# Will this change to a Trainium2 kernel pass its check?

The kernel runs 3 model parts in a row (beit, dsv2, gptneo) on the 8 cores of one Trainium2 chip. It is written with Tile and Bass and kept as a source tree under src/, which a build step joins into one file. The check builds it, runs it in the instruction-level simulator with the race detector on, and compares the outputs with a reference. The source before the change passes.

## The change

~~~diff
--- a/src/beit/config.py
+++ b/src/beit/config.py
@@ -1,4 +1,4 @@
-from src.common.types import WAY8
+from src.common.types import SHARE, WAY8
 T, D, FF = 512, 1024, 4096 // 8
 HEADS, DH = 2, 64
 KT, TT, MT = D // 128, T // 128, FF // 128
@@ -8,6 +8,10 @@
 SPAN = 1023 - 127
 ORDER = (1, 2, 3, 0)
 GROUPS = ((1, 4), (0, 1))
+def place(t):
+    g = next(g for g, (first, last) in enumerate(GROUPS) if first <= t < last)
+    at = (t - GROUPS[g][0]) * SHARE
+    return g, slice(at, at + SHARE)
 SPEC = {
     "beit_w_q": (None, WAY8), "beit_w_k": (None, WAY8), "beit_w_v": (None, WAY8),
     "beit_b_q": (WAY8,), "beit_b_k": (WAY8,), "beit_pos_bias": (WAY8, None),
--- a/src/beit/ffn.py
+++ b/src/beit/ffn.py
@@ -1,20 +1,20 @@
-from src.beit.config import D, GROUPS, KT, MT
+from src.beit.config import D, KT, MT, place
 from src.common.banks import WIDE
 from src.common.matmul import accumulate
-from src.common.types import ACT, SHARE
+from src.common.types import ACT
 def run(env, t):
     up(env, t)
     yield
     down(env, t)
 def up(env, t):
     nc, sb, hid = env.nc, env.sb, env.sb[f"beit.hid{t % 2}"]
-    group = next(g for g, (first, last) in enumerate(GROUPS) if first <= t < last)
-    acts, at = sb[f"beit.h2T_all{group}"], (t - GROUPS[group][0]) * SHARE
+    group, own = place(t)
+    acts = sb[f"beit.h2T_all{group}"]
     for pair in range(0, MT, 2):
         ps = env.ps.take(WIDE, (2, 128))
         for i in (0, 1):
             cols = slice((pair + i) * 128, (pair + i + 1) * 128)
-            accumulate(nc, ps[:, i, :], [(sb["beit.w_up"][:, j, cols], acts[:, :, j, at : at + SHARE]) for j in range(KT)])
+            accumulate(nc, ps[:, i, :], [(sb["beit.w_up"][:, j, cols], acts[:, :, j, own]) for j in range(KT)])
         for i in (0, 1):
             env.marks[f"beit.up{t}"] = nc.scalar.activation(hid[:, pair + i, :], ps[:, i, :], ACT.Gelu_apprx_tanh, bias=env.vec("beit.b_up", pair + i))
 def down(env, t):
--- a/src/beit/finish.py
+++ b/src/beit/finish.py
@@ -1,4 +1,4 @@
-from src.beit.config import D, KT, OWN, TT
+from src.beit.config import D, GROUPS, KT, OWN, TT, place
 from src.common import reduce
 from src.common.banks import TURN
 from src.common.types import ALU, BF, F32, SHARE
@@ -7,12 +7,14 @@
     ps = reduce.columns(env, sb["beit.parts"][:, t], KT)
     y = env.small.tile([128, KT, SHARE], F32, name="y")
     nc.vector.tensor_tensor(y[:], ps[:], env.vec.spread("beit.ls_m", SHARE), ALU.mult)
-    nc.vector.tensor_tensor(sb["beit.yT"][:, t], y[:], sb["beit.base_m"][:, :, t * SHARE : (t + 1) * SHARE], ALU.add)
+    group, own = place(t)
+    nc.vector.tensor_tensor(sb[f"beit.yT{group}"][:, :, own], y[:], sb["beit.base_m"][:, :, t * SHARE : (t + 1) * SHARE], ALU.add)
     yield
 def output(env):
     nc, sb = env.nc, env.sb
     flat, rows = sb["beit.y_flat"], sb["beit.y_rows"]
-    nc.vector.tensor_copy(flat[:].rearrange("p j (a t) -> p a j t", a=TT), sb["beit.yT"][:])
+    for group, (first, last) in enumerate(GROUPS):
+        nc.vector.tensor_copy(flat[:, :, first * SHARE : last * SHARE], sb[f"beit.yT{group}"][:])
     ps = env.ps.take(TURN, (D,), BF, OWN)
     for j in range(KT):
         nc.tensor.transpose(ps[:, j * 128 : (j + 1) * 128], flat[:, j, :], env.k["eye"])
--- a/src/beit/norm.py
+++ b/src/beit/norm.py
@@ -5,8 +5,10 @@
 def run(env):
     nc, sb = env.nc, env.sb
     for t in range(TT):
-        ((mean, rstd),) = norms.rows_mean_rstd(env, [sb[f"beit.in{t}"]], D, EPS)
-        nc.vector.tensor_scalar(sb[f"beit.xn{t}"][:], sb[f"beit.in{t}"][:], mean, rstd, ALU.subtract, ALU.mult)
+        x, xn = sb[f"beit.in{t}"], sb[f"beit.xn{t}"]
+        last = t == TT - 1
+        mean, rstd = norms.rows_mean_rstd_act(env, x[:], xn[:], D, EPS) if last else norms.rows_mean_rstd(env, x, D, EPS)
+        nc.vector.tensor_scalar(xn[:], x[:], mean, rstd, ALU.subtract, ALU.mult)
     env.vec.turn("beit")
     for j in range(KT):
         ps = env.ps.take(TURN, (T,), BF)
--- a/src/beit/plan.py
+++ b/src/beit/plan.py
@@ -27,23 +27,21 @@
     *(Buf(f"beit.hid{i}", (MT, 128), BF, "beit.ffn", "dsv2.hand") for i in range(2)),
     Buf("beit.w_down", (MT, D), BF, "start", "dsv2.hand"),
     Buf("beit.part", (TT, D), BF, "beit.ffn", "dsv2.hand"),
-    Buf("beit.yT", (TT, KT, SHARE), BF, "beit.ffn", "dsv2.norm"),
+    *(Buf(f"beit.yT{g}", (KT, (b - a) * SHARE), BF, "beit.ffn", "dsv2.norm") for g, (a, b) in enumerate(GROUPS)),
     Buf("beit.y_flat", (KT, OWN), BF, "dsv2.norm", "dsv2.norm"),
     Buf("beit.y_rows", (D,), BF, "dsv2.norm", "neo.cache", OWN),
     Buf("beit.mix_all", (TT, 128), BF, "beit.qkv", "dsv2.hand"),
     *(Buf(f"beit.h2T_all{g}", (8, KT, (b - a) * SHARE), BF, "beit.qkv", "dsv2.hand") for g, (a, b) in enumerate(GROUPS)),
     Buf("beit.parts", (TT, D), BF, "beit.qkv", "dsv2.hand"),
 ]
-PROBES = tuple(f"probe{i}" for i in range(4))
-BUFS += [Buf(n, (8, 16), BF, "beit.qkv", "beit.attention") for n in PROBES]
-LANDING = (*PROBES, "beit.mix_all", "beit.h2T_all0", "beit.h2T_all1", "beit.parts")
+LANDING = ("beit.mix_all", "beit.h2T_all0", "beit.h2T_all1", "beit.parts")
 def loads(env):
     ins = env.ins
     whole = lambda tile: tile[:]
     blocks = lambda ap: ap.rearrange("(j p) n -> p j n", p=128)
     out = [Load(f"beit.in{t}", whole, ins["beit_x"][t * 128 : (t + 1) * 128, :], ("sync", "scalar")[t % 2]) for t in range(TT)]
-    out += vectors.loads("beit", VECTORS, ins, "scalar")
     out += [Load(f"beit.w_{n}", whole, blocks(ins[f"beit_w_{n}"][:, :])) for n in "qkv"]
+    out += vectors.loads("beit", VECTORS, ins)
     out.append(Load("beit.bias", whole, windows(ins["beit_pos_bias"])))
     out.append(Load("beit.w_o", whole, blocks(ins["beit_w_o"][:, :])))
     out.append(Load("beit.w_up", whole, blocks(ins["beit_w_up"][:, :])))
--- a/src/common/exchange.py
+++ b/src/common/exchange.py
@@ -10,11 +10,6 @@
         with self.tc.high_priority():
             inc = self.handle.remote_dma_broadcast_einops(dst, src, remote_sem=sem, **pattern)
         return self.handle.wait_inc(sem, inc, acquire=[dst])
-    def probe(self, dst, src):
-        sem = self.handle.sems[self.next]
-        self.next += 1
-        inc = self.handle.remote_dma_broadcast_einops(dst, src, remote_sem=sem, repeat="R p t -> S p R t")
-        return self.handle.wait_inc(sem, inc, acquire=[dst], block_collective=True)
     def gather(self, dst, src, pattern):
         return self._send(dst, src, repeat=pattern)
     def swap(self, dst, src, pattern):
--- a/src/common/norms.py
+++ b/src/common/norms.py
@@ -7,16 +7,21 @@
     env.nc.scalar.activation(out[:], v, ACT.Ln, bias=eps, scale=scale)
     env.nc.scalar.activation(out[:], out[:], ACT.Exp, scale=-0.5)
     return out
-def rows_mean_rstd(env, tiles, width, eps):
+def rows_mean_rstd(env, x, width, eps):
     nc, n = env.nc, width // CHUNK
-    both = env.small.tile([128, len(tiles), 2], F32, name="both")
-    for i, x in enumerate(tiles):
-        parts = env.small.tile([128, n, 6], F32, name="parts")
-        for c in range(n):
-            nc.vector.bn_stats(out=parts[:, c, :], in_=x[:, c * CHUNK : (c + 1) * CHUNK])
-        nc.vector.bn_aggr(out=both[:, i, :], in_=parts[:])
-    r = rsqrt(env, both[:, :, 1], (len(tiles),), eps=eps)
-    return [(both[:, i, 0:1], r[:, i : i + 1]) for i in range(len(tiles))]
+    both, parts = env.small.tile([128, 2], F32, name="both"), env.small.tile([128, n, 6], F32, name="parts")
+    for c in range(n):
+        nc.vector.bn_stats(out=parts[:, c, :], in_=x[:, c * CHUNK : (c + 1) * CHUNK])
+    nc.vector.bn_aggr(out=both[:], in_=parts[:])
+    return both[:, 0:1], rsqrt(env, both[:, 1:2], (1,), eps=eps)[:]
+def rows_mean_rstd_act(env, x, junk, width, eps):
+    nc = env.nc
+    total, mean, minus, square = (env.small.tile([128, 1], F32, name=f"act_{n}") for n in ("total", "mean", "minus", "square"))
+    nc.scalar.activation(junk, x, ACT.Identity, accum_out=total[:])
+    nc.vector.tensor_scalar(mean[:], total[:], 1.0 / width, None, ALU.mult)
+    nc.vector.tensor_scalar(minus[:], total[:], -1.0 / width, None, ALU.mult)
+    nc.scalar.activation(junk, x, ACT.Square, bias=minus[:], accum_out=square[:])
+    return mean[:], rsqrt(env, square[:], (1,), 1.0 / width, eps)[:]
 def column_sums(env, x):
     _, blocks, n = x.shape
     ps = env.ps.take(SMALL, (n,))
--- a/src/common/stream.py
+++ b/src/common/stream.py
@@ -2,7 +2,7 @@
 from src.common.order import after
 RING = 64
 PIECE = 1024
-LIMIT, SMALL = 1 << 20, 1 << 16
+LIMIT, SMALL = 3 << 20, 1 << 16
 class Load(NamedTuple):
     buf: str
     dst: object
--- a/src/dsv2/hand.py
+++ b/src/dsv2/hand.py
@@ -1,50 +1,50 @@
 from src.common import norms
 from src.common.banks import SMALL, TURN
 from src.common.matmul import accumulate
-from src.common.types import ALU, BF, F32, SHARE
-from src.dsv2.config import EPS, HALF, KH, KL, LORA, ROPE
+from src.common.types import ALU, BF, F32
+from src.dsv2.config import EPS, HALF, KH, KL, LORA, OWN, ROPE
 KEY, NORM = KL, KL + 1
 BLOCKS = KL + 3
-def run(env, a):
+def run(env):
     nc, sb, w = env.nc, env.sb, env.sb["dsv2.w_kv"]
-    y, out = sb["beit.yT"][:, a + 1], sb["dsv2.latT_own"][:, a]
-    over = lambda t, n: t.unsqueeze(1).to_broadcast([128, n, SHARE])
-    env.ex.gather(sb["dsv2.hT"][:, a], y, "R p j t -> S p R j t")
-    h = env.small.tile([128, 2, KH, SHARE], BF, name="gained")
+    y, out = sb["beit.yT0"], sb["dsv2.latT_own"]
+    over = lambda t, n: t.unsqueeze(1).to_broadcast([128, n, OWN])
+    env.ex.gather(sb["dsv2.hT"][:], y[:], "R p j t -> S p R j t")
+    h = env.work.tile([128, 2, KH, OWN], BF, name="gained")
     for half in (0, 1):
-        gain = env.vec("dsv2.g_a")[:, half * KH : (half + 1) * KH].unsqueeze(2).to_broadcast([128, KH, SHARE])
-        nc.vector.tensor_tensor(h[:, half], y, gain, ALU.mult)
-    squares = norms.squares(env, y)
+        gain = env.vec("dsv2.g_a")[:, half * KH : (half + 1) * KH].unsqueeze(2).to_broadcast([128, KH, OWN])
+        nc.vector.tensor_tensor(h[:, half], y[:], gain, ALU.mult)
+    squares = norms.squares(env, y[:])
     yield
-    ps = env.ps.take(TURN, (KL + 1, SHARE))
+    ps = env.ps.take(TURN, (KL + 1, OWN))
     product = lambda out, cols: accumulate(nc, out, [(w[:, half, j, cols], h[:, half, j, :]) for half in (0, 1) for j in range(KH)])
     for m in range(KL):
         product(ps[:, m, :], slice(m * 128, (m + 1) * 128))
     product(ps[:ROPE, KEY, :], slice(LORA, LORA + ROPE))
-    v = env.small.tile([128, 2, SHARE], F32, name="both_v")
+    v = env.small.tile([128, 2, OWN], F32, name="both_v")
     nc.vector.tensor_scalar(v[:, 0], norms.column_sums(env, squares), 1.0 / HALF, EPS, ALU.mult, ALU.add)
     squares = norms.squares(env, ps[:, :KL])
-    key = env.small.tile([128, SHARE], BF, name="key")
+    key = env.small.tile([128, OWN], BF, name="key")
     nc.vector.tensor_copy(key[:ROPE], ps[:ROPE, KEY, :])
     yield
-    mean = env.small.tile([128, SHARE], F32, name="mean_lat")
+    mean = env.small.tile([128, OWN], F32, name="mean_lat")
     nc.vector.tensor_scalar(mean[:], norms.column_sums(env, squares), 1.0 / LORA, None, ALU.mult)
     nc.vector.scalar_tensor_tensor(v[:, 1], v[:, 0], EPS, mean[:], ALU.mult, ALU.add)
-    r = norms.rsqrt(env, v[:], (2, SHARE))
-    lat = env.small.tile([128, KL, SHARE], F32, name="lat")
+    r = norms.rsqrt(env, v[:], (2, OWN))
+    lat = env.work.tile([128, KL, OWN], F32, name="lat")
     nc.vector.tensor_tensor(lat[:], ps[:, :KL], over(r[:, 1], KL), ALU.mult)
-    nc.vector.tensor_tensor(out[:, :KL], lat[:], env.vec.spread("dsv2.g_c", SHARE), ALU.mult)
-    turn_key(env, out[:, KEY], key, r[:, 0], a)
+    nc.vector.tensor_tensor(out[:, :KL], lat[:], env.vec.spread("dsv2.g_c", OWN), ALU.mult)
+    turn_key(env, out[:, KEY], key, r[:, 0])
     nc.vector.tensor_copy(out[:, NORM], r[:, 0])
     nc.vector.tensor_tensor(out[:, NORM + 1], r[:, 0], out[:, NORM], ALU.subtract)
-    env.ex.gather(sb["dsv2.latT"][:, a], out, "R p j t -> S p R j t")
-def turn_key(env, out, key, r, a):
-    nc, own = env.nc, slice(a * SHARE, (a + 1) * SHARE)
-    ps = env.ps.take(SMALL, (2, SHARE))
-    turn = env.small.tile([128, 2, SHARE], F32, name="turn")
+    env.ex.gather(sb["dsv2.latT"][:], out[:], "R p j t -> S p R j t")
+def turn_key(env, out, key, r):
+    nc = env.nc
+    ps = env.ps.take(SMALL, (2, OWN))
+    turn = env.small.tile([128, 2, OWN], F32, name="turn")
     for i, (table, angles) in enumerate((("twin", "cos"), ("twin_turn", "sin"))):
         nc.tensor.matmul(ps[:, i, :], lhsT=env.k[table][:ROPE], rhs=key[:ROPE], start=True, stop=True)
-        nc.vector.tensor_tensor(turn[:, i], ps[:, i], env.sb[f"dsv2.{angles}_ownT"][:, own], ALU.mult)
+        nc.vector.tensor_tensor(turn[:, i], ps[:, i], env.sb[f"dsv2.{angles}_ownT"][:], ALU.mult)
     nc.vector.tensor_tensor(turn[:, 0], turn[:, 0], turn[:, 1], ALU.add)
     nc.vector.tensor_tensor(out, turn[:, 0], r, ALU.mult)
 
--- a/src/dsv2/lift.py
+++ b/src/dsv2/lift.py
@@ -1,19 +1,24 @@
 from src.common.banks import WIDE
 from src.common.matmul import accumulate
-from src.dsv2.config import DV, HEADS, KL
+from src.common.types import SHARE
+from src.dsv2.config import DV, HEADS, KL, T, TT
 from src.dsv2.hand import KEY
-def run(env, a):
-    nc, sb, flat = env.nc, env.sb, env.sb[f"dsv2.lat_flat{a % 2}"]
-    here, lat = slice(a * 128, (a + 1) * 128), sb["dsv2.latT"][:, a]
+from src.dsv2.query import natural
+def run(env):
+    nc, sb, flat, lat = env.nc, env.sb, env.sb["dsv2.lat_flat"], env.sb["dsv2.latT"]
     w = sb["dsv2.w_lift"][:].rearrange("p j (h c) -> p j h c", h=HEADS)
-    env.marks[f"dsv2.lift{a}"] = nc.vector.tensor_copy(flat[:].rearrange("p j (r t) -> p r j t", r=8), lat[:, :, :KL, :])
-    nc.scalar.copy(sb["dsv2.k_rotT"][:, here].rearrange("p (r t) -> p r t", r=8), lat[:, :, KEY, :])
+    for a in range(TT):
+        out = flat[:, :, a * 128 : (a + 1) * 128].rearrange("p j (r t) -> p r j t", r=8)
+        copy = nc.scalar.copy if a == 1 else nc.vector.tensor_copy
+        env.marks["dsv2.lift"] = copy(out, lat[:, :, :KL, a * SHARE : (a + 1) * SHARE])
+    nc.scalar.copy(sb["dsv2.k_rotT"][:].rearrange("p (a r t) -> p a r t", a=TT, r=8), natural(lat[:, :, KEY, :]))
     yield
-    ps = env.ps.take(WIDE, (HEADS, 128))
     for h in range(HEADS):
-        accumulate(nc, ps[:, h, :], [(w[:, j, h, :DV], flat[:, j, :]) for j in range(KL)])
-    env.evac.copy(sb["dsv2.kT"][:, :, here], ps[:])
-    ps = env.ps.take(WIDE, (HEADS * DV,))
-    accumulate(nc, ps[:], [(flat[:, j, :], w[:, j, :, DV:]) for j in range(KL)])
-    env.evac.copy(sb["dsv2.v"][:, a, :], ps[:])
+        ps = env.ps.take(WIDE, (T,))
+        accumulate(nc, ps[:], [(w[:, j, h, :DV], flat[:, j, :]) for j in range(KL)])
+        env.evac.copy(sb["dsv2.kT"][:, h, :], ps[:])
+    for a in range(TT):
+        ps = env.ps.take(WIDE, (HEADS * DV,))
+        accumulate(nc, ps[:], [(flat[:, j, a * 128 : (a + 1) * 128], w[:, j, :, DV:]) for j in range(KL)])
+        env.evac.copy(sb["dsv2.v"][:, a, :], ps[:])
 
--- a/src/dsv2/plan.py
+++ b/src/dsv2/plan.py
@@ -14,14 +14,14 @@
     Buf("dsv2.wide", (TT, 128), BF, "beit.ffn", "beit.ffn"),
     *(Buf(f"dsv2.{n}T", (T,), BF, "beit.ffn", "dsv2.attention") for n in ("cos", "sin")),
     *(Buf(f"dsv2.{n}_ownT", (OWN,), BF, "beit.ffn", "dsv2.hand") for n in ("cos", "sin")),
-    Buf("dsv2.latT_own", (TT, BLOCKS, SHARE), BF, "dsv2.hand", "dsv2.attention"),
+    Buf("dsv2.latT_own", (BLOCKS, OWN), BF, "dsv2.hand", "dsv2.attention"),
     Buf("dsv2.qT", (HEADS, T), BF, "dsv2.attention", "dsv2.attention"),
-    *(Buf(f"dsv2.q_raw{i}", (128,), BF, "dsv2.attention", "dsv2.attention") for i in range(2)),
-    *(Buf(f"dsv2.q_norm{i}", (128,), F32, "dsv2.attention", "dsv2.attention") for i in range(2)),
-    *(Buf(f"dsv2.q_sin{i}", (128,), F32, "dsv2.attention", "dsv2.attention") for i in range(2)),
+    Buf("dsv2.q_raw", (T,), BF, "dsv2.attention", "dsv2.attention"),
+    Buf("dsv2.q_norm", (T,), F32, "dsv2.attention", "dsv2.attention"),
+    Buf("dsv2.q_sin", (T,), F32, "dsv2.attention", "dsv2.attention"),
     Buf("dsv2.q_rotT", (T,), BF, "dsv2.attention", "dsv2.attention"),
     Buf("dsv2.w_lift", (KL, LIFTW), BF, "start", "dsv2.attention"),
-    *(Buf(f"dsv2.lat_flat{i}", (KL, 128), BF, "dsv2.attention", "dsv2.attention") for i in range(2)),
+    Buf("dsv2.lat_flat", (KL, T), BF, "dsv2.attention", "dsv2.attention"),
     Buf("dsv2.kT", (HEADS, T), BF, "dsv2.attention", "dsv2.attention"),
     Buf("dsv2.k_rotT", (T,), BF, "dsv2.attention", "dsv2.attention"),
     Buf("dsv2.v", (TT, 256), BF, "dsv2.attention", "dsv2.attention"),
@@ -41,8 +41,8 @@
     Buf("dsv2.w_down", (MT, D), BF, "dsv2.norm", "neo.attention"),
     Buf("dsv2.yT", (TT, KT, SHARE), BF, "dsv2.experts", "end"),
     Buf("dsv2.y_rows", (D,), BF, "dsv2.experts", "end", SHARE),
-    Buf("dsv2.hT", (TT, 8, KH, SHARE), BF, "beit.qkv", "dsv2.attention"),
-    Buf("dsv2.latT", (TT, 8, BLOCKS, SHARE), BF, "beit.qkv", "dsv2.attention"),
+    Buf("dsv2.hT", (8, KH, OWN), BF, "beit.qkv", "dsv2.attention"),
+    Buf("dsv2.latT", (8, BLOCKS, OWN), BF, "beit.qkv", "dsv2.attention"),
     Buf("dsv2.parts", (TT, D), BF, "dsv2.attention", "end"),
     Buf("dsv2.h2T_all", (TT, 8, KT, SHARE), BF, "dsv2.attention", "neo.cache"),
 ]
--- a/src/dsv2/project.py
+++ b/src/dsv2/project.py
@@ -16,7 +16,7 @@
     x2, h = sb["dsv2.x2T"][:, a], env.small.tile([128, KT, SHARE], F32, name="scaled2")
     ps = reduce.columns(env, sb["dsv2.parts"][:, a], KT)
     halves = lambda ap: ap.rearrange("p (h j) t -> p h j t", h=2)
-    y = sb["beit.yT"][:, a + 1].unsqueeze(1).to_broadcast([128, 2, KH, SHARE])
+    y = sb["beit.yT0"][:, :, a * SHARE : (a + 1) * SHARE].unsqueeze(1).to_broadcast([128, 2, KH, SHARE])
     nc.vector.tensor_tensor(halves(x2), halves(ps[:]), y, ALU.add)
     squares = norms.squares(env, x2)
     yield
--- a/src/dsv2/query.py
+++ b/src/dsv2/query.py
@@ -1,22 +1,25 @@
 from src.common.banks import SMALL, WIDE
 from src.common.matmul import accumulate
 from src.common.types import ALU
-from src.dsv2.config import HEADS, KH
+from src.dsv2.config import HEADS, KH, T, TT
 from src.dsv2.hand import NORM
-def run(env, a):
-    nc, sb, w = env.nc, env.sb, env.sb["dsv2.wf_q"]
-    here, acts, raw, norm = slice(a * 128, (a + 1) * 128), sb["dsv2.hT"][:, a], sb[f"dsv2.q_raw{a % 2}"], sb[f"dsv2.q_norm{a % 2}"]
-    ps = env.ps.take(WIDE, (HEADS + 1, 128))
+def natural(ap):
+    return ap.rearrange("p r (a t) -> p a r t", a=TT)
+def run(env):
+    nc, sb, w, acts = env.nc, env.sb, env.sb["dsv2.wf_q"], env.sb["dsv2.hT"]
+    raw, norm = sb["dsv2.q_raw"], sb["dsv2.q_norm"]
+    banks = [env.ps.take(WIDE, (T,)) for _ in range(HEADS + 1)]
     for m in (HEADS, 0, 1):
-        accumulate(nc, ps[:, m, :], [(w[:, j, m * 128 : (m + 1) * 128], acts[:, :, j, :]) for j in range(KH)])
-    parts = sb["dsv2.latT"][:, a]
-    nc.vector.tensor_tensor(norm[:].rearrange("p (r t) -> p r t", r=8), parts[:, :, NORM, :], parts[:, :, NORM + 1, :], ALU.add)
-    nc.vector.tensor_tensor(raw[:], ps[:, HEADS, :], norm[:], ALU.mult)
+        accumulate(nc, banks[m][:], [(w[:, j, m * 128 : (m + 1) * 128], natural(acts[:, :, j, :])) for j in range(KH)])
+    parts = sb["dsv2.latT"]
+    nc.vector.tensor_tensor(norm[:].rearrange("p (a r t) -> p a r t", a=TT, r=8), natural(parts[:, :, NORM, :]), natural(parts[:, :, NORM + 1, :]), ALU.add)
+    nc.vector.tensor_tensor(raw[:], banks[HEADS][:], norm[:], ALU.mult)
     yield
-    turned = env.ps.take(SMALL, (128,))
+    turned = env.ps.take(SMALL, (T,))
     nc.tensor.matmul(turned[:], lhsT=env.k["turn"], rhs=raw[:], start=True, stop=True)
-    nc.vector.tensor_tensor(sb["dsv2.qT"][:, :, here], ps[:, :HEADS, :], norm[:].unsqueeze(1).to_broadcast([128, HEADS, 128]), ALU.mult)
-    nc.vector.tensor_tensor(raw[:], raw[:], sb["dsv2.cosT"][:, here], ALU.mult)
-    nc.vector.tensor_tensor(sb[f"dsv2.q_sin{a % 2}"][:], turned[:], sb["dsv2.sinT"][:, here], ALU.mult)
-    nc.vector.tensor_tensor(sb["dsv2.q_rotT"][:, here], sb[f"dsv2.q_sin{a % 2}"][:], raw[:], ALU.add)
+    for h in range(HEADS):
+        nc.vector.tensor_tensor(sb["dsv2.qT"][:, h, :], banks[h][:], norm[:], ALU.mult)
+    nc.vector.tensor_tensor(raw[:], raw[:], sb["dsv2.cosT"][:], ALU.mult)
+    nc.vector.tensor_tensor(sb["dsv2.q_sin"][:], turned[:], sb["dsv2.sinT"][:], ALU.mult)
+    nc.vector.tensor_tensor(sb["dsv2.q_rotT"][:], sb["dsv2.q_sin"][:], raw[:], ALU.add)
 
--- a/src/schedule.py
+++ b/src/schedule.py
@@ -33,13 +33,10 @@
 def first_half(env):
     env.phase("start")
     norms.load_tables(env)
-    warm.spin(env, 18)
+    warm.spin(env, 34)
     env.phase("beit.qkv")
-    with env.ex.open("beit", [env.sb[n] for n in (*beit_plan.LANDING, *dsv2_plan.HANDED)], 24):
-        env.ex.probe(env.sb["probe0"][:], env.k.idle[:, :16])
+    with env.ex.open("beit", [env.sb[n] for n in (*beit_plan.LANDING, *dsv2_plan.HANDED)], 18):
         weave(beit_norm.run(env), beit_qkv.run(env))
-        env.ex.probe(env.sb["probe1"][:], env.sb["beit.hT"][:, 7, 496:])
-        env.ex.probe(env.sb["probe2"][:], env.sb["beit.kT"][:, :16])
         env.load_own([*beit_plan.own_loads(env), *dsv2_plan.own_loads(env)])
         env.phase("beit.attention")
         attention = [beit_attention.run(env, t) for t in ORDER]
@@ -54,22 +51,24 @@
         dsv2_fold.tables(env)
         dsv2_fold.run(env)
         U = lambda t: beit_ffn.run(env, t)
-        H = lambda t: chain(beit_finish.run(env, t), dsv2_hand.run(env, t - 1))
+        F = lambda t: beit_finish.run(env, t)
         pipeline([U(1), U(2), U(3)])
         env.phase("dsv2.hand", env.marks["beit.up1"])
-        weave(H(1), U(0))
-        pipeline([H(2), H(3), beit_finish.run(env, 0)], lag=3)
+        weave(F(1), U(0))
+        run_all(F(2), F(3), dsv2_hand.run(env), F(0))
 def second_half(env):
     env.phase("dsv2.attention")
     env.landing["beit_rows"] = env.nc.dram_tensor("beit_rows", [8, 64, 1024], BF)
     env.landing["dsv2_rows"] = env.nc.dram_tensor("dsv2_rows", [3, 8, 16, 2048], BF)
     landing = [*(env.sb[n] for n in (*dsv2_plan.LANDING, *neo_plan.LANDING)), *env.landing.values()]
     with env.ex.open("dsv2", landing, 16):
-        block = lambda a: chain(*(stage(env, a) for stage in (dsv2_query.run, dsv2_lift.run, dsv2_attention.run, dsv2_project.run)))
+        block = lambda a: chain(dsv2_attention.run(env, a), dsv2_project.run(env, a))
         N = lambda a: dsv2_project.norm(env, a)
-        run_all(block(0))
-        weave(block(1), chain(block(2)))
-        env.phase("dsv2.norm", env.marks["dsv2.lift2"])
+        query, lift = dsv2_query.run(env), dsv2_lift.run(env)
+        next(query), next(lift)
+        run_all(lift, query)
+        pipeline([block(0), block(1), block(2)])
+        env.phase("dsv2.norm", env.marks["dsv2.lift"])
         run_all(N(0), N(1), N(2))
         beit_finish.output(env)
         env.phase("dsv2.experts")
~~~

## Review

Nothing has been read yet. The change drops probes, merges hand, query and lift stages, rewrites the row norm statistics and raises the stream LIMIT. It edits the two halves of src/schedule.py. These lines are to show the order of phases, exchanges and generators there before the change.

~~~text
$ cat -n src/schedule.py | sed -n '1,80p'
1	from src.beit import attention as beit_attention
2	from src.beit import ffn as beit_ffn
3	from src.beit import finish as beit_finish
4	from src.beit import norm as beit_norm
5	from src.beit import plan as beit_plan
6	from src.beit import project as beit_project
7	from src.beit import qkv as beit_qkv
8	from src.beit.config import ORDER
9	from src.common import norms, warm
10	from src.common.order import chain, pipeline, weave
11	from src.common.order import run as run_all
12	from src.common.types import BF, ENG
13	from src.dsv2 import attention as dsv2_attention
14	from src.dsv2 import experts as dsv2_experts
15	from src.dsv2 import finish as dsv2_finish
16	from src.dsv2 import fold as dsv2_fold
17	from src.dsv2 import hand as dsv2_hand
18	from src.dsv2 import lift as dsv2_lift
19	from src.dsv2 import plan as dsv2_plan
20	from src.dsv2 import project as dsv2_project
21	from src.dsv2 import query as dsv2_query
22	from src.gptneo import attention as neo_attention
23	from src.gptneo import cache as neo_cache
24	from src.gptneo import finish as neo_finish
25	from src.gptneo import norm as neo_norm
26	from src.gptneo import plan as neo_plan
27	from src.gptneo import project as neo_project
28	from src.gptneo import qkv as neo_qkv
29	PHASES = [
30	    "start", "beit.qkv", "beit.attention", "beit.ffn", "dsv2.hand", "dsv2.attention", "dsv2.norm",
31	    "dsv2.experts", "neo.cache", "neo.attention", "end",
32	]
33	def first_half(env):
34	    env.phase("start")
35	    norms.load_tables(env)
36	    warm.spin(env, 18)
37	    env.phase("beit.qkv")
38	    with env.ex.open("beit", [env.sb[n] for n in (*beit_plan.LANDING, *dsv2_plan.HANDED)], 24):
39	        env.ex.probe(env.sb["probe0"][:], env.k.idle[:, :16])
40	        weave(beit_norm.run(env), beit_qkv.run(env))
41	        env.ex.probe(env.sb["probe1"][:], env.sb["beit.hT"][:, 7, 496:])
42	        env.ex.probe(env.sb["probe2"][:], env.sb["beit.kT"][:, :16])
43	        env.load_own([*beit_plan.own_loads(env), *dsv2_plan.own_loads(env)])
44	        env.phase("beit.attention")
45	        attention = [beit_attention.run(env, t) for t in ORDER]
46	        next(attention[0])
47	        beit_qkv.values(env)
48	        pipeline(attention)
49	        beit_norm.own(env)
50	        run_all(beit_project.run(env, 0), beit_project.run(env, 1))
51	        env.tc.no_sync_barrier()
52	        env.phase("beit.ffn", env.marks["beit.project0"])
53	        env.vec.turn("dsv2")
54	        dsv2_fold.tables(env)
55	        dsv2_fold.run(env)
56	        U = lambda t: beit_ffn.run(env, t)
57	        H = lambda t: chain(beit_finish.run(env, t), dsv2_hand.run(env, t - 1))
58	        pipeline([U(1), U(2), U(3)])
59	        env.phase("dsv2.hand", env.marks["beit.up1"])
60	        weave(H(1), U(0))
61	        pipeline([H(2), H(3), beit_finish.run(env, 0)], lag=3)
62	def second_half(env):
63	    env.phase("dsv2.attention")
64	    env.landing["beit_rows"] = env.nc.dram_tensor("beit_rows", [8, 64, 1024], BF)
65	    env.landing["dsv2_rows"] = env.nc.dram_tensor("dsv2_rows", [3, 8, 16, 2048], BF)
66	    landing = [*(env.sb[n] for n in (*dsv2_plan.LANDING, *neo_plan.LANDING)), *env.landing.values()]
67	    with env.ex.open("dsv2", landing, 16):
68	        block = lambda a: chain(*(stage(env, a) for stage in (dsv2_query.run, dsv2_lift.run, dsv2_attention.run, dsv2_project.run)))
69	        N = lambda a: dsv2_project.norm(env, a)
70	        run_all(block(0))
71	        weave(block(1), chain(block(2)))
72	        env.phase("dsv2.norm", env.marks["dsv2.lift2"])
73	        run_all(N(0), N(1), N(2))
74	        beit_finish.output(env)
75	        env.phase("dsv2.experts")
76	        U = lambda a, *columns: dsv2_experts.up(env, a, *columns)
77	        D, F = (lambda a: dsv2_experts.down(env, a)), (lambda a: dsv2_finish.run(env, a))
78	        run_all(U(0, range(0, 3)))
79	        weave(neo_cache.run(env), U(0, range(3, 7)))
80	        env.phase("neo.cache", env.marks["dsv2.up0"])
~~~

The change removes probe from src/common/exchange.py and lowers a count of semaphores. These lines are to show how semaphores are counted and waited.

~~~text
$ cat -n src/common/exchange.py | sed -n '1,70p'
1	from src.common.types import ALL
2	class Exchange:
3	    def __init__(self, tc):
4	        self.tc, self.handle, self.next = tc, None, 0
5	    def open(self, name, landing, count):
6	        return Opened(self, name, [t[:] for t in landing], count)
7	    def _send(self, dst, src, **pattern):
8	        sem = self.handle.sems[self.next]
9	        self.next += 1
10	        with self.tc.high_priority():
11	            inc = self.handle.remote_dma_broadcast_einops(dst, src, remote_sem=sem, **pattern)
12	        return self.handle.wait_inc(sem, inc, acquire=[dst])
13	    def probe(self, dst, src):
14	        sem = self.handle.sems[self.next]
15	        self.next += 1
16	        inc = self.handle.remote_dma_broadcast_einops(dst, src, remote_sem=sem, repeat="R p t -> S p R t")
17	        return self.handle.wait_inc(sem, inc, acquire=[dst], block_collective=True)
18	    def gather(self, dst, src, pattern):
19	        return self._send(dst, src, repeat=pattern)
20	    def swap(self, dst, src, pattern):
21	        return self._send(dst, src, rearrange=pattern)
22	class Opened:
23	    def __init__(self, exchange, name, landing, count):
24	        self.exchange = exchange
25	        self.context = exchange.tc.collective(replica_groups=ALL, shared_outs=landing, sems=count, stream=name)
26	    def __enter__(self):
27	        self.exchange.handle, self.exchange.next = self.context.__enter__(), 0
28	    def __exit__(self, *error):
29	        self.exchange.handle = None
30	        return self.context.__exit__(*error)
~~~

Each exchange send takes the next semaphore of the opened collective; the one named beit asks for 24 before the change and 18 after. Where does the library define collective, wait_inc and block_collective?

~~~text
$ grep -rnE 'def tile_critical|def collective|def wait_inc|def remote_dma_broadcast|def no_sync_barrier|def high_priority|block_collective|def alloc_semaphore|shared_outs' lib/concourse
(library or docs, not printed)
~~~

The grep pointed to lib/concourse/tile.py lines 607 to 771 for the collective. What do wait_inc and block_collective guard?

~~~text
$ cat -n lib/concourse/tile.py | sed -n '680,759p'
(library or docs, not printed)
~~~

Lines 760 on of lib/concourse/tile.py continue wait_inc: what does block_collective hold back?

~~~text
$ cat -n lib/concourse/tile.py | sed -n '760,838p'
(library or docs, not printed)
~~~

Lines 727 to 782 of lib/concourse/tile.py say that an executed wait holds back the later sends, signals and waits of the same collective, and that a crossbar transpose scheduled after a marker waits for its arrivals. src/common/banks.py is still unread. Which PSUM bank kinds and slot counts exist, and how does take allocate?

~~~text
$ grep -rnE . src/common/banks.py
1:from src.common.types import F32, P
2:BANK = 2048
3:WIDE = (0, 1, 2)
4:TURN = (3, 4)
5:SMALL = (5, 6, 7)
6:class Banks:
7:    def __init__(self, pool):
8:        self.pool, self.count, self.turn = pool, 0, {}
9:    def take(self, ring, shape, dtype=F32, rows=P):
10:        i = self.turn.get(ring, 0)
11:        self.turn[ring] = (i + 1) % len(ring)
12:        self.count += 1
13:        label = f"bank{ring[i]}_{self.count}"
14:        return self.pool.tile([rows, *shape], dtype, name=label, tag=label, offset=ring[i] * BANK)
~~~

src/common/banks.py rotates WIDE over banks 0 to 2 at fixed offsets; the new query takes three and lift five more before query's second part reads two of the three for qT. In what order does run, weave, chain and pipeline of src/common/order.py advance generators?

~~~text
$ cat -n src/common/order.py | sed -n '1,24p'
1	from concourse import mybir
2	SYNC, LATER = (
3	    mybir.DependencyInfo(c, mybir.DependencyReason.DATA) for c in (mybir.DependencyClass.Sync, mybir.DependencyClass.NoSync)
4	)
5	def after(tc, late, early, info=SYNC):
6	    tc.add_manual_dep(late, early.ins.name, info)
7	def run(*threads):
8	    for thread in threads:
9	        for _ in thread:
10	            pass
11	def pipeline(threads, lag=1):
12	    active, threads, step = [], list(threads), 0
13	    while active or threads:
14	        if threads and step % lag == 0:
15	            active.insert(0, threads.pop(0))
16	        active = [t for t in active if next(t, active) is not active]
17	        step += 1
18	def weave(*threads):
19	    active = list(threads)
20	    while active:
21	        active = [t for t in active if next(t, active) is not active]
22	def chain(*threads):
23	    for thread in threads:
24	        yield from thread
~~~

src/common/order.py line 7 exhausts lift before query's remainder, so lift's five WIDE takes precede query's qT reads of two of its three banks. Which docs lines say what Tile does with a tile placed by offset over one still read?

~~~text
$ grep -rnE 'offset=|overlapp|[Rr]elease[sd]?\b.*(tile|slot)|(tile|slot).*[Rr]elease' docs
(library or docs, not printed)
~~~

The grep pointed to docs/trainium-docs/programming-models/02-tile.md lines 29 to 69 for tiles placed by offset, which gain waits on earlier tiles written there. What happens when the earlier tile is read again afterwards in program order?

~~~text
$ cat -n docs/trainium-docs/programming-models/02-tile.md | sed -n '44,92p'
(library or docs, not printed)
~~~

docs 02-tile.md line 48 answers that a new tile's first write waits for the last use of earlier tiles there. The new query and lift run before all attention blocks, which are now pipelined together. Which PSUM banks and shared tiles p, pT and mixT does src/dsv2/attention.py use, and in which yields?

~~~text
$ cat -n src/dsv2/attention.py | sed -n '1,27p'
1	from src.common import softmax
2	from src.common.banks import SMALL, TURN, WIDE
3	from src.common.matmul import accumulate
4	from src.common.types import BF
5	from src.dsv2.config import HEADS, ROPE, SCALE, T, TT
6	def run(env, a):
7	    nc, sb, pT = env.nc, env.sb, env.sb[f"dsv2.pT{a % 2}"]
8	    here, n = slice(a * 128, (a + 1) * 128), (a + 1) * 128
9	    ps = [sb[f"dsv2.p{2 * (a % 2) + h}"] for h in range(HEADS)]
10	    for h in range(HEADS):
11	        lanes = slice(h * ROPE, (h + 1) * ROPE)
12	        s = env.ps.take(WIDE, (T,))
13	        nc.tensor.matmul(s[:, :n], lhsT=sb["dsv2.qT"][:, h, here], rhs=sb["dsv2.kT"][:, h, :n], start=True, stop=False)
14	        nc.tensor.matmul(s[:, :n], lhsT=sb["dsv2.q_rotT"][lanes, here], rhs=sb["dsv2.k_rotT"][lanes, :n], start=False, stop=False)
15	        nc.tensor.matmul(s[:, here], lhsT=env.k["eye"], rhs=env.k["mask"], start=False, stop=True)
16	        softmax.rows(env, ps[h][:, :n], s[:, :n], SCALE)
17	    yield
18	    turned = env.ps.take(TURN, (HEADS, TT, 128), BF)
19	    for h in range(HEADS):
20	        for r in range(a + 1):
21	            nc.tensor.transpose(turned[:, h, r, :], ps[h][:, r * 128 : (r + 1) * 128], env.k["eye"])
22	        env.evac.copy(pT[:, h, : a + 1], turned[:, h, : a + 1])
23	    yield
24	    mix = env.ps.take(SMALL, (HEADS, 128))
25	    for h in range(HEADS):
26	        accumulate(nc, mix[:, h, :], [(sb["dsv2.v"][:, r, h * 128 : (h + 1) * 128], pT[:, h, r, :]) for r in range(a + 1)])
27	    env.evac.copy(sb["dsv2.mixT"][:, a], mix[:])
~~~

Docs line 48 states the wait of a new tile on earlier tiles, and line 62 one deadlock. Which other docs lines decide whether a read traced after that new tile's write is reordered ahead or refused as a deadlock?

~~~text
$ grep -rnE '[Dd]eadlock detected|program order|trace order|traced (later|earlier|after|before)|[Rr]eorder|BassTileRelease|priority' docs/trainium-docs/programming-models/02-tile.md
(library or docs, not printed)
~~~

Line 110 of docs 02-tile.md keeps dependencies and, under the default scheduler, gives an idle engine the ready instruction of best priority; line 206 concerns only a written order. Which sends, fixed orders and constants does src hold?

~~~text
$ grep -rnE 'ex\.(gather|swap)|accum_out|manual_schedule|def load_own|gpsimd|KVW|KL =|OWN =|GROUPS =|^T, |tc\.add|sequential' src
src/gptneo/project.py:11:    env.ex.gather(sb["neo.parts"][:], part[:], "R t n -> S (R t) n")
src/schedule.py:89:    with env.tc.manual_schedule(engines={ENG.PE, ENG.Pool}):
src/common/order.py:6:    tc.add_manual_dep(late, early.ins.name, info)
src/common/consts.py:13:        nc.gpsimd.memset(self["eye"], 0.0)
src/common/consts.py:15:        nc.gpsimd.memset(self["flip"], 0.0)
src/common/consts.py:17:        nc.gpsimd.memset(self["mask"], 0.0)
src/common/consts.py:18:        nc.gpsimd.affine_select(self["mask"], self["mask"], pattern=[[-1, P]], compare_op=ALU.is_ge, fill=NEVER, base=0, channel_multiplier=1)
src/common/consts.py:19:        nc.gpsimd.memset(self["ones"], 1.0)
src/common/consts.py:21:            nc.gpsimd.tensor_copy(self["turn"][:, c : c + 32], self["eye"][:, c ^ 32 : (c ^ 32) + 32])
src/common/consts.py:24:                nc.gpsimd.tensor_copy(self[n][:, c : c + half], self["turn" if n == "twin_turn" else "eye"][:, :half])
src/common/consts.py:26:        nc.gpsimd.tensor_copy(wide[:, :P], self["eye"])
src/common/consts.py:27:        nc.gpsimd.memset(wide[:, P:], 1.0)
src/common/consts.py:33:        nc.gpsimd.affine_select(out, out, pattern=[[step, P]], compare_op=ALU.not_equal, fill=1.0, base=base, channel_multiplier=1)
src/common/env.py:10:    def load_own(self, items):
src/common/softmax.py:11:    nc.scalar.activation(out, s, ACT.Exp, bias=top[:n], scale=scale, accum_out=total[:n])
src/beit/config.py:2:T, D, FF = 512, 1024, 4096 // 8
src/beit/config.py:5:OWN = 64
src/beit/config.py:10:GROUPS = ((1, 4), (0, 1))
src/beit/project.py:29:    env.ex.gather(sb[f"beit.h2T_all{group}"][:], h2T[:], "R p j t -> S p R j t")
src/beit/finish.py:21:    env.ex.gather(every[:, :, :], rows[:], "R q n -> S R q n")
src/beit/attention.py:29:    env.ex.swap(sb["beit.mix_all"][:, t], sb["beit.mix"][:, t], "R (S t) c -> S (R t) c")
src/beit/ffn.py:26:    env.ex.swap(sb["beit.parts"][:, t], part[:, t], "R (S t) n -> S (R t) n")
src/dsv2/experts.py:30:        env.ex.gather(sb["neo.x_parts"][:], part[128 - SHARE :, :], "R t n -> S (R t) n")
src/dsv2/experts.py:31:    env.ex.swap(sb["dsv2.parts"][:, a], part[:], "R (S t) n -> S (R t) n")
src/dsv2/config.py:2:T, D, HALF = 384, 2048, 1024
src/dsv2/config.py:4:QW, KVW, LIFTW = HEADS * (NOPE + ROPE), LORA + ROPE, HEADS * (NOPE + DV)
src/dsv2/config.py:8:OWN = 48
src/dsv2/hand.py:12:    env.ex.gather(sb["dsv2.hT"][:, a], y, "R p j t -> S p R j t")
src/dsv2/hand.py:40:    env.ex.gather(sb["dsv2.latT"][:, a], out, "R p j t -> S p R j t")
src/dsv2/project.py:13:    env.ex.swap(sb["dsv2.parts"][:, a], part[:], "R (S t) n -> S (R t) n")
src/dsv2/project.py:26:    env.ex.gather(sb["dsv2.h2T_all"][:, a], sb["dsv2.h2T"][:, a], "R p j t -> S p R j t")
src/dsv2/project.py:30:        env.ex.gather(sb["neo.res"][:], rounded[:], "R p j t -> S p R j t")
src/dsv2/plan.py:6:from src.dsv2.config import D, EXPERT, HEADS, HID, KH, KL, KT, KVW, LIFTW, MT, OWN, QW, SHARED, T, TT, VECTORS
src/dsv2/plan.py:10:    Buf("dsv2.w_kv", (2, KH, KVW), BF, "start", "dsv2.hand"),
src/dsv2/finish.py:17:    env.ex.gather(every[a], rows[:], "R t n -> S R t n")
~~~

Line 110 of docs 02-tile.md leaves reordering open to ready instructions under the default scheduler. Does the changed kernel pass its check? Matmul dimensions and the total of SBUF stay open.

## Verdict

1. The change merges hand, query and lift over all columns, drops probes, moves the sums of beit's last row tile to the scalar engine and raises LIMIT.
2. Main risk: query still has two of its three WIDE banks to read after its yield, and run(lift, query) traces five more takes before query's qT reads. Tile docs line 48 makes a new bank's first write wait for the old tile's last use; line 110 lets the scheduler take ready instructions in another order on engines that manual_schedule does not list, such as vector. The qT reads need the banks and norm, none from lift, so no cycle follows.
3. Semaphores: mix 4, h2T 2, parts 4, hT 1 and latT 1 make 12 sends, under 18. Each arrival keeps its acquire marker.
4. Layout: yT0 and latT keep (a t) columns; natural restores (a r t), matching lat_flat and the tables. Attention blocks reuse p and pT after their traced reads.
5. Open: total SBUF (work grows by gained and lat) and matmul limits on three free dimensions. These likely fit.

Forecast: passes.

## The check

~~~text
tile_stack_beit_dsv2_gptneo.py: 43 modules, 1248 lines
Relative error of output 0 in the simulator: 3.433e-03
Relative error of output 1 in the simulator: 5.895e-03
Relative error of output 2 in the simulator: 6.501e-03
1 passed
~~~

## What the pass rests on

The changed kernel passes with relative errors of 3.433e-03, 5.895e-03 and 6.501e-03. The bank reuse between lift and query likely rests on the free order of the vector engine, which line 89 of src/schedule.py before the change does not list. Onto which engines does src/common/evac.py put the copies that lift traces before query's reads?

~~~text
$ cat -n src/common/evac.py | sed -n '1,17p'
1	from src.common.types import ACT, ALU
2	class Evac:
3	    def __init__(self, nc):
4	        self.nc, self.turn = nc, 0
5	    def _dve(self):
6	        self.turn ^= 1
7	        return self.turn
8	    def copy(self, out, src):
9	        if self._dve():
10	            self.nc.vector.tensor_copy(out, src)
11	        else:
12	            self.nc.scalar.copy(out, src)
13	    def affine(self, out, src, scale, bias):
14	        if self._dve():
15	            self.nc.vector.tensor_scalar(out, src, scale, bias, ALU.mult, ALU.add)
16	        else:
17	            self.nc.scalar.activation(out, src, ACT.Identity, bias=bias, scale=scale)
~~~

Line 206 of docs 02-tile.md, found earlier, speaks of a written order that cannot run. What exactly does manual_schedule fix, and for which engines and instructions?

~~~text
$ cat -n docs/trainium-docs/programming-models/02-tile.md | sed -n '180,215p'
(library or docs, not printed)
~~~

Line 89 of src/schedule.py before the change already names ENG.PE and ENG.Pool. What is ENG in src, which members appear, and where are evac copies and manual orders used?

~~~text
$ grep -rnE 'ENG\b|manual_schedule|evac\.copy' src
src/gptneo/project.py:10:        env.evac.copy(part[:, c : c + 512], ps[:])
src/gptneo/cache.py:12:            env.evac.copy(out[:, h, b : b + 8, :], ps[:])
src/schedule.py:12:from src.common.types import BF, ENG
src/schedule.py:88:    with env.tc.manual_schedule(engines={ENG.PE, ENG.Pool}):
src/common/types.py:7:ENG = mybir.EngineType
src/beit/ffn.py:25:        env.evac.copy(part[:, t, c : c + 512], ps[:])
src/beit/qkv.py:14:    env.evac.copy(sb["beit.vT"][:], vT[:])
src/beit/qkv.py:20:    env.evac.copy(sb["beit.v"][:], ps[:])
src/dsv2/experts.py:27:        env.evac.copy(part[:, c : c + 512], ps[:])
src/dsv2/project.py:12:        env.evac.copy(part[:, c : c + 512], ps[:])
src/dsv2/lift.py:19:        env.evac.copy(sb["dsv2.kT"][:, h, :], ps[:])
src/dsv2/lift.py:23:        env.evac.copy(sb["dsv2.v"][:, a, :], ps[:])
src/dsv2/finish.py:15:        env.evac.copy(rows[:, c * 128 : c * 128 + 1024], turned[:])
src/dsv2/attention.py:22:        env.evac.copy(pT[:, h, : a + 1], turned[:, h, : a + 1])
src/dsv2/attention.py:27:    env.evac.copy(sb["dsv2.mixT"][:, a], mix[:])
~~~

Evac lines 8 to 12 alternate copies between vector and scalar; docs lines 184 to 208 say manual_schedule fixes a listed engine's written order within its region, and that the compile ends in a deadlock where an instruction waits for a pool slot freed only by a later one on its own engine. Which EngineType member names the vector engine?

~~~text
$ grep -rnE 'EngineType\.(DVE|Vector)\b' lib/concourse/tile.py
(nothing)
~~~

Do lines 60 to 75 of src/schedule.py hold run_all(lift, query) once, with which indentation?

~~~text
$ cat -n src/schedule.py | sed -n '58,91p'
58	        run_all(F(2), F(3), dsv2_hand.run(env), F(0))
59	def second_half(env):
60	    env.phase("dsv2.attention")
61	    env.landing["beit_rows"] = env.nc.dram_tensor("beit_rows", [8, 64, 1024], BF)
62	    env.landing["dsv2_rows"] = env.nc.dram_tensor("dsv2_rows", [3, 8, 16, 2048], BF)
63	    landing = [*(env.sb[n] for n in (*dsv2_plan.LANDING, *neo_plan.LANDING)), *env.landing.values()]
64	    with env.ex.open("dsv2", landing, 16):
65	        block = lambda a: chain(dsv2_attention.run(env, a), dsv2_project.run(env, a))
66	        N = lambda a: dsv2_project.norm(env, a)
67	        query, lift = dsv2_query.run(env), dsv2_lift.run(env)
68	        next(query), next(lift)
69	        run_all(lift, query)
70	        pipeline([block(0), block(1), block(2)])
71	        env.phase("dsv2.norm", env.marks["dsv2.lift"])
72	        run_all(N(0), N(1), N(2))
73	        beit_finish.output(env)
74	        env.phase("dsv2.experts")
75	        U = lambda a, *columns: dsv2_experts.up(env, a, *columns)
76	        D, F = (lambda a: dsv2_experts.down(env, a)), (lambda a: dsv2_finish.run(env, a))
77	        run_all(U(0, range(0, 3)))
78	        weave(neo_cache.run(env), U(0, range(3, 7)))
79	        env.phase("neo.cache", env.marks["dsv2.up0"])
80	        run_all(D(0), U(2), D(2))
81	        weave(F(0), U(1, range(0, 4)))
82	        run_all(neo_norm.run(env))
83	        run_all(U(1, range(4, 7)))
84	        env.phase("neo.attention")
85	        run_all(neo_qkv.run(env), F(2), neo_attention.run(env), neo_project.run(env), D(1))
86	        run_all(neo_finish.base(env), neo_finish.run(env), F(1))
87	def run(env):
88	    with env.tc.manual_schedule(engines={ENG.PE, ENG.Pool}):
89	        first_half(env)
90	        second_half(env)
~~~

Line 88 of src/schedule.py answers that PE and Pool keep the written order through both halves, and line 69 traces lift before query's remainder. The EngineType grep named no vector member. What does the check report when the qT reads depend on query's later turned matmul?

PE keeps the written order (src/schedule.py line 88), so lift's kT matmul precedes query's turned matmul. That kT matmul takes the WIDE bank of query's banks[0] and waits for the qT read of it. The order runs because this vector read needs no later PE instruction and can be issued ahead. With a dependency of qT on turned, kT waits for the bank, the bank for qT, qT for turned, and turned for kT on PE. The build should then stop with a deadlock.

~~~diff
--- a/src/dsv2/query.py
+++ b/src/dsv2/query.py
@@ -1,5 +1,6 @@
 from src.common.banks import SMALL, WIDE
 from src.common.matmul import accumulate
+from src.common.order import after
 from src.common.types import ALU
 from src.dsv2.config import HEADS, KH, T, TT
 from src.dsv2.hand import NORM
@@ -16,9 +17,10 @@
     nc.vector.tensor_tensor(raw[:], banks[HEADS][:], norm[:], ALU.mult)
     yield
     turned = env.ps.take(SMALL, (T,))
-    nc.tensor.matmul(turned[:], lhsT=env.k["turn"], rhs=raw[:], start=True, stop=True)
+    turn = nc.tensor.matmul(turned[:], lhsT=env.k["turn"], rhs=raw[:], start=True, stop=True)
     for h in range(HEADS):
-        nc.vector.tensor_tensor(sb["dsv2.qT"][:, h, :], banks[h][:], norm[:], ALU.mult)
+        read = nc.vector.tensor_tensor(sb["dsv2.qT"][:, h, :], banks[h][:], norm[:], ALU.mult)
+        after(env.tc, read.ins, turn)
     nc.vector.tensor_tensor(raw[:], raw[:], sb["dsv2.cosT"][:], ALU.mult)
     nc.vector.tensor_tensor(sb["dsv2.q_sin"][:], turned[:], sb["dsv2.sinT"][:], ALU.mult)
     nc.vector.tensor_tensor(sb["dsv2.q_rotT"][:], sb["dsv2.q_sin"][:], raw[:], ALU.add)
~~~

Deadlock at the build: Tile's scheduler stops with "Deadlock detected!", PE held at lift's first kT matmul, which waits for the WIDE bank that the qT read has not released.

~~~text
tile_stack_beit_dsv2_gptneo.py: 43 modules, 1250 lines
E   concourse.bass_interp.DeadlockException: Deadlock detected!
E   Tile neo_b_o_2072 (needed by I-3211, InstRemoteWaitInc from src/common/stream.py:41) is waiting for a slot of tag 'neo_b_o' (without tag= or offset=, a tile's tag is its name) of pool 'arena' (bufs=1); live tiles on the bytes of that tag's free slots: dsv2_w_lift_153.
E   Tile neo_w_o_2782 (needed by I-3216, InstRemoteWaitInc from src/common/stream.py:41) is waiting for a slot of tag 'neo_w_o' (without tag= or offset=, a tile's tag is its name) of pool 'arena' (bufs=1); live tiles on the bytes of that tag's free slots: dsv2_w_gate_849.
E   Tile neo_v_past_2071 (needed by I-3210, InstRemoteWaitInc from src/common/stream.py:41) is waiting for a slot of tag 'neo_v_past' (without tag= or offset=, a tile's tag is its name) of pool 'arena' (bufs=1); live tiles on the bytes of that tag's free slots: neo_k_past_1591.
E   Tile bank0_72_1368 (needed by I-1369, InstMatmult from src/common/matmul.py:4) is waiting for a slot of tag 'bank0_72' (without tag= or offset=, a tile's tag is its name) of pool 'banks' (bufs=1); live tiles on the bytes of that tag's free slots: bank0_69_1333.
E   If tiles on the same bytes must be live at the same time, give one of them other bytes, for example with offset= or a larger ring window.
Core 0 deadlocked waiting for tile slot neo_b_o_2072 (space=SB, bytes=524288, tag=Some("neo_b_o_arena_95")) in I-3211
Core 0 deadlocked waiting for tile slot neo_w_o_2782 (space=SB, bytes=1048576, tag=Some("neo_w_o_arena_95")) in I-3216
Core 0 deadlocked waiting for tile slot neo_v_past_2071 (space=SB, bytes=1048576, tag=Some("neo_v_past_arena_95")) in I-3210
Core 0 deadlocked waiting for tile slot bank0_72_1368 (space=PSUM, bytes=262144, tag=Some("bank0_72_banks_104")) in I-1369
(cores stuck: [0]; every core's waits and its program are in check.log)
1 failed
~~~

## Why

In src/schedule.py, manual_schedule lists PE and Pool, and run_all(lift, query) writes lift's kT matmuls ahead of query's turned matmul. The first kT matmul reuses the WIDE bank of banks[0], which query's qT read on the vector engine has to finish with first. That read takes banks[0] and norm, neither from a later PE instruction, so the order can run. The changed kernel passed; with only a dependency of the qT reads on turned added, the build deadlocked: bank0_72, needed by a matmul, waited while bank0_69 was live, likely kT's bank and banks[0]. The runs do not isolate the removed probes, LIMIT or the norm statistics. In these runs, bank reuse under PE's written order held while the old tile's last read needed no later-written PE instruction, and failed once it did.

Read before the verdict: src/schedule.py:1-80, src/common/exchange.py:1-70, lib/concourse/tile.py:680-759, lib/concourse/tile.py:760-838, src/common/order.py:1-24, docs/trainium-docs/programming-models/02-tile.md:44-92, src/dsv2/attention.py:1-27.
